# Will this change to a Trainium2 kernel pass its check?

The kernel runs 3 model parts in a row (falcon3, mt5d, qwen306) on the 8 cores of one Trainium2 chip. It is written with Tile and Bass and kept as a source tree under src/, which a build step joins into one file. The check builds it, runs it in the instruction-level simulator with the race detector on, and compares the outputs with a reference. The source before the change passes.

## The change

~~~diff
--- a/src/common/kernel.py
+++ b/src/common/kernel.py
@@ -22,5 +22,4 @@
         self.batch = [Batch(self, f"c{i}", line) for i, line in enumerate((self.A, self.A, self.G))]
         self.y0_all = nc.dram_tensor("y0_all", [256, 2048], BF16)
         self.y1_all = nc.dram_tensor("y1_all", [192, 768], BF16)
-        self.tail_all = nc.dram_tensor("tail_all", [256, 384], BF16)
 
--- a/src/falcon3/wo.py
+++ b/src/falcon3/wo.py
@@ -40,5 +40,5 @@
 def send_squares(k):
     k.x.gather(k.f.ssq_all[:], k.f.ssq[:], "R p f -> S (R p) f")
 def send_residual(k):
-    k.x.scatter(k.f.x1_own[:], k.f.x1b[:], "R p S f -> S p R f", block=True)
+    k.x.scatter(k.f.x1_own[:], k.f.x1b[:], "R p S f -> S p R f")
 
--- a/src/mt5d/attention.py
+++ b/src/mt5d/attention.py
@@ -2,6 +2,7 @@
 from src.common.arena import BF16
 from src.common.kernel import X
 from src.common.warm import warm
+from src.mt5d import out
 from src.mt5d.config import SCALE
 def scores(k, g):
     p = k.m
@@ -40,13 +41,11 @@
     p = k.m
     rows = p.rows
     turns = [turned(k, g, rows[g]) for g in range(3)]
-    b = k.bank[6]
-    for h in range(12):
+    def product(h, out):
         g, i = h // 4, h % 4
         k.P.wait(turns[g])
-        out = b[64 * (h % 2):64 * (h % 2) + 64, 32 * (h // 2):32 * (h // 2) + 32]
         for u in range(2):
             mm = k.pe.matmul(out, p.v_all[u][:, 64 * h:64 * h + 64], p.pT[g][:, u, 32 * i:32 * i + 32], start=u == 0, stop=u == 1, skip_group_check=True)
-    k.V.wait(k.P.up(mm))
-    p.mix_in = k.V.up(k.dve.tensor_copy(p.mix[:], b[:, 0:192].rearrange("p (i n) -> p i n", i=6)))
+        return mm
+    out.mix(k, (6, 0), product)
 
--- a/src/mt5d/cross.py
+++ b/src/mt5d/cross.py
@@ -2,7 +2,7 @@
 from src.common.arena import BF16
 from src.common.kernel import X
 from src.common.warm import warm
-from src.mt5d import memory
+from src.mt5d import memory, out
 from src.mt5d.config import SCALE
 def scores(k, g):
     p = k.m
@@ -23,15 +23,18 @@
     k.dve.reduce_max(m, b[0][:], X)
     ready = softmax.shift(k, m, SCALE, k.V.up(k.dve.reduce_max(m2, b[1][:, 0:128], X)), m2)
     softmax.exps(k, p.cp[g][:, 0:512], b[0][:], m, SCALE, r, ready)
-    return softmax.exps(k, p.cp[g][:, 512:640], b[1][:, 0:128], m, SCALE, r2, ready)
+    tails = p.cp[g][:, 512:640].rearrange("p (u b n) -> p b u n", u=2, b=4)
+    return softmax.exps(k, tails, b[1][:, 0:128].rearrange("p (b u n) -> p b u n", b=4, u=2), m, SCALE, r2, ready)
 def turned(k, g, rows, free):
     p = k.m
     b = k.bank[6 + g % 2].bitcast(BF16)
     k.P.wait(rows, free)
     for t in range(5):
-        full = k.pe.transpose(b[:, 128 * t:128 * t + 128], p.cp[g][:, 128 * t:128 * t + 128], k.c.ident[:])
+        k.pe.transpose(b[:, 128 * t:128 * t + 128], p.cp[g][:, 128 * t:128 * t + 128], k.c.ident[:])
+    for u in range(2):
+        full = k.pe.transpose(b[64 - 64 * u:128 - 64 * u, 640:768], p.cp[g][:, 512 + 64 * u:576 + 64 * u], k.c.ident[:])
     k.V.wait(k.P.up(full))
-    return k.V.up(k.dve.tensor_copy(p.cpT[g][:], b[:, 0:640].rearrange("p (t n) -> p t n", t=5)))
+    return k.V.up(k.dve.tensor_copy(p.cpT[g][:], b[:, 0:768].rearrange("p (t n) -> p t n", t=6)))
 def first(k):
     p = k.m
     full = [scores(k, g) for g in range(3)]
@@ -45,14 +48,12 @@
     turns = []
     for g in range(3):
         turns.append(turned(k, g, rows[g], turns[0] if g == 2 else None))
-    b = k.bank[0]
     k.P.wait(exp[0])
-    for h in range(12):
+    def product(h, out):
         g, i = h // 4, h % 4
         k.P.wait(turns[g])
-        out = b[64 * (h % 2):64 * (h % 2) + 64, 32 * (h // 2):32 * (h // 2) + 32]
-        for t in range(5):
-            mm = k.pe.matmul(out, memory.values(k, h, t), p.cpT[g][:, t, 32 * i:32 * i + 32], start=t == 0, stop=t == 4, skip_group_check=True)
-    k.A.wait(k.P.up(mm))
-    p.mix_in = k.A.up(k.act.copy(p.mix[:], b[:, 0:192].rearrange("p (i n) -> p i n", i=6)))
+        for n, (values, keys, t) in enumerate(memory.values(k, h)):
+            mm = k.pe.matmul(out, values, p.cpT[g][keys, t, 32 * i:32 * i + 32], start=n == 0, stop=n == 5, skip_group_check=True)
+        return mm
+    out.mix(k, (0, 1), product)
 
--- a/src/mt5d/load.py
+++ b/src/mt5d/load.py
@@ -19,8 +19,8 @@
         paired(k, "w" + n, "w_" + n, 3)
 def second(k):
     plain(k, "wo", "w_o", 3)
+def third(k):
     paired(k, "wcq", "w_cq", 3)
-def third(k):
     plain(k, "wco", "w_co", 3)
     paired(k, "gate", "w_gate")
     paired(k, "up", "w_up")
--- a/src/mt5d/memory.py
+++ b/src/mt5d/memory.py
@@ -31,16 +31,16 @@
     p = k.m
     k.x.gather(p.ck_all[:], p.ck[:].rearrange("p m n -> p (m n)"), "R p f -> S p R f")
     k.x.gather(p.cv_all[:], p.cv[:], "R p f -> S p R f")
-    k.x.gather(k.tail_all[:, :], p.cv2[:], "R p f -> S (R p) f")
-def tail(k):
-    p = k.m
-    k.sp.dma_start(out=p.cv_tail[:].rearrange("p (a f) -> p a f", a=2), in_=k.tail_all[:, :].rearrange("(a p) f -> p a f", a=2))
+    for u in range(2):
+        k.x.gather(p.cv_tail[u][:], p.cv2[16 * u:16 * u + 16, :], "R p f -> S (R p) f")
 def keys(k, h, lo, hi):
     m, i = h // 2, h % 2
     a, j = m // 3, m % 3
     return k.m.ck_all[64 * i:64 * i + 64, 4 * a:4 * a + 4, 160 * j + lo:160 * j + hi]
-def values(k, h, tile):
-    if tile == 4:
-        return k.m.cv_tail[:, 64 * h:64 * h + 64]
-    return k.m.cv_all[:, 4 * (h // 6) + tile, 64 * (h % 6):64 * (h % 6) + 64]
+def values(k, h):
+    a, j = h // 6, h % 6
+    dims = slice(64 * j, 64 * j + 64)
+    whole = [(k.m.cv_all[:, 4 * a + t, dims], slice(128), t) for t in range(4)]
+    rows = slice(64 * a, 64 * a + 64)
+    return whole + [(k.m.cv_tail[u][rows, dims], rows, 4 + (u ^ a)) for u in range(2)]
 
--- a/src/mt5d/out.py
+++ b/src/mt5d/out.py
@@ -1,9 +1,26 @@
 from src.common.kernel import ALU
-from src.common.products import columns
+from src.common.tokens import pairs
+def mix(k, banks, product):
+    p = k.m
+    p.mix_in = []
+    for half, (bank, line, copy) in enumerate(zip(banks, (k.A, k.V), (k.act.copy, k.dve.tensor_copy))):
+        b = k.bank[bank]
+        for h in range(6 * half, 6 * half + 6):
+            at = 32 * (h // 2 - 3 * half)
+            mm = product(h, b[64 * (h % 2):64 * (h % 2) + 64, at:at + 32])
+        line.wait(k.P.up(mm))
+        to = p.mix[:, 3 * half:3 * half + 3, :]
+        p.mix_in.append(line.up(copy(to, b[:, 0:96].rearrange("p (i n) -> p i n", i=3))))
 def add_to_x(k, name, bank):
     p = k.m
-    w = getattr(p, name)
-    k.P.wait(p.mix_in, *p.w_in[name])
-    k.V.wait(columns(k, k.bank[bank], w, p.mix, 6, 6, 32), p.x_in)
-    p.x_in = k.V.up(k.dve.tensor_tensor(p.x[:], k.bank[bank][:, 0:192].rearrange("p (i n) -> p i n", i=6), p.x[:], ALU.add))
+    w, b = getattr(p, name), k.bank[bank]
+    k.P.wait(*p.w_in[name])
+    for half in range(2):
+        k.P.wait(p.mix_in[half])
+        for i in range(6):
+            for j in range(3 * half, 3 * half + 3):
+                mm = k.pe.matmul(b[:, 32 * i:32 * i + 32], w[:, j, pairs(i)], p.mix[:, j, :], start=i == 0 and j == 0, stop=j == 5,
+                                 skip_group_check=True)
+    k.V.wait(k.P.up(mm), p.x_in)
+    p.x_in = k.V.up(k.dve.tensor_tensor(p.x[:], b[:, 0:192].rearrange("p (i n) -> p i n", i=6), p.x[:], ALU.add))
 
--- a/src/mt5d/plan.py
+++ b/src/mt5d/plan.py
@@ -16,7 +16,7 @@
         D = a.region("D")
         self.ck_all = D.take("m_ck_all", [128, 8, 480], BF16, (F_FFN, M_CROSS))
         self.cv_all = D.take("m_cv_all", [128, 8, 384], BF16, (F_FFN, M_CROSS))
-        self.cv_tail = D.take("m_cv_tail", [128, 768], BF16, (F_FFN, M_CROSS))
+        self.cv_tail = [D.take(f"m_cv_tail{u}", [128, 384], BF16, (F_FFN, M_CROSS)) for u in range(2)]
         A = a.region("A")
         for n, last in (("wq", M_QKV), ("wk", M_QKV), ("wv", M_QKV), ("wo", M_MID), ("wcq", M_MID)):
             setattr(self, n, A.take("m_" + n, [128, 6, 768], BF16, (F_FFN, last)))
@@ -48,7 +48,8 @@
         self.pT = [S.take(f"m_pT{i}", [96, 2, 128], BF16, (M_SELF, M_SELF)) for i in range(3)]
         S = a.region("S", 13, 8)
         self.cp = [S.take(f"m_cp{i}", [128, 640], BF16, (M_CROSS, M_CROSS)) for i in range(3)]
-        self.cpT = [S.take(f"m_cpT{i}", [128, 5, 128], BF16, (M_CROSS, M_CROSS)) for i in range(3)]
+        over_k = a.region("B0", 18)
+        self.cpT = [(over_k if i == 2 else S).take(f"m_cpT{i}", [128, 6, 128], BF16, (M_CROSS, M_CROSS)) for i in range(3)]
         E = a.region("E", 8, 8)
         self.hn = E.take("m_hn", [128, 6, 24], BF16, (M_CO, M_FFN))
         self.hid = E.take("m_hid", [128, 2, 192], BF16, (M_FFN, M_FFN))
--- a/src/schedule.py
+++ b/src/schedule.py
@@ -36,12 +36,11 @@
     with Section(k):
         memory.turn(k)
         memory.project(k)
-        warm(k, 4, 4)
     for t in range(2):
         with Section(k):
             if t == 0:
                 k.w.hold_sent(p.mix[1])
-                load.gate_up(k, 0)
+                load.gate_up(k, 0, "gate")
             wo.run(k, t)
         wo.send(k, t)
     with Section(k):
@@ -50,9 +49,9 @@
         warm(k, 4, 20)
     wo.send_squares(k)
     wo.send_residual(k)
-    memory.send(k)
     with Section(k):
         k.w.hold_sent(p.x1g[1])
+        load.gate_up(k, 0, "up")
         for group in (1, 2, 3):
             load.gate_up(k, group)
         load.down(k)
@@ -66,8 +65,8 @@
     with Section(k):
         k.w.hold_sent(k.f.part[0])
         m_load.first(k, "vq")
+        m_load.second(k)
         down.product(k, range(6, 13))
-    memory.tail(k)
     with Section(k):
         tables(k, LN_EXP)
         qkv.begin(k, reduce.add_up(k, 0, 4, k.V))
@@ -78,13 +77,15 @@
     with Section(k):
         qkv.keys_values(k, factor)
     qkv.send(k)
+    memory.send(k)
     with Section(k):
         k.w.hold_sent(p.k)
-        m_load.second(k)
         m_load.third(k)
         qkv.query(k, "wq", 4, factor)
         warm(k, 7, 6)
     with Section(k):
+        q_load.keys(k, 0, 8)
+        q_load.front(k)
         m_attention.first(k)
     with Section(k):
         m_attention.second(k)
@@ -95,7 +96,6 @@
         k.G.wait(p.q_in)
     down.send(k, 1)
     with Section(k):
-        q_load.keys(k, 0, 8)
         cross.first(k)
     with Section(k):
         cross.second(k)
@@ -106,12 +106,11 @@
     with Section(k):
         tables(k, GELU)
         k.w.hold_sent(p.hn)
-        q_load.front(k)
-        q_load.values(k, 0, 1)
+        q_load.values(k, 0, 8)
         reduce.add_up(k, 1, 4, k.A)
         k.turner.run(k, 7, (5, 6, 7))
     with Section(k):
-        q_load.values(k, 1, 5)
+        q_load.rest(k)
         m_ffn.run(k)
     m_ffn.send(k)
 def qwen306(k):
@@ -126,9 +125,6 @@
         reduce.rows(k, (4, 6))
     reduce.send(k)
     with Section(k):
-        k.w.hold_sent(k.m.next)
-        q_load.values(k, 5, 8)
-        q_load.rest(k)
         q_qkv.take_x(k, 4)
         warm(k, 7, 4)
         q_qkv.turn(k, *q_qkv.project(k, 5))
@@ -170,8 +166,8 @@
     m.norm = Columns(k, m_config.TILES, m_config.COLS, m_config.DIM, m.sq, m.hg, m.r)
     q.norm = Columns(k, q_config.TILES, q_config.SEQ, q_config.DIM, q.sq, q.hg, q.r)
     k.turner = cache.Turner(k)
-    into = (*f.mix_all, f.x1_all, f.ssq_all, f.x1_own, *f.part_in, m.k_all, *m.v_all, m.ck_all, m.cv_all, m.h_all, m.part_in, m.next_in, q.sum1, q.sum2)
-    k.x = Exchange(k, 22, [t[:] for t in into] + [t[:, :] for t in (k.y0_all, k.y1_all, k.tail_all)])
+    into = (*f.mix_all, f.x1_all, f.ssq_all, f.x1_own, *f.part_in, m.k_all, *m.v_all, m.ck_all, m.cv_all, *m.cv_tail, m.h_all, m.part_in, m.next_in, q.sum1, q.sum2)
+    k.x = Exchange(k, 23, [t[:] for t in into] + [t[:, :] for t in (k.y0_all, k.y1_all)])
     with tc.manual_schedule():
         falcon3(k)
         mt5d(k)
~~~

## Review

The diff moves calls between Sections in src/schedule.py and moves memory.send behind qkv.send, so the order there decides the gathers and the loads. Which calls stand in each Section from the Falcon3 part to the cross attention calls before the change?

~~~text
$ cat -n src/schedule.py | sed -n '28,107p'
28	        front.run(k, attention.start)
29	        front.own_x(k)
30	        warm(k, 7, 2)
31	        attention.first(k)
32	    attention.send(k, 0)
33	    with Section(k):
34	        attention.second(k)
35	    attention.send(k, 1)
36	    with Section(k):
37	        memory.turn(k)
38	        memory.project(k)
39	        warm(k, 4, 4)
40	    for t in range(2):
41	        with Section(k):
42	            if t == 0:
43	                k.w.hold_sent(p.mix[1])
44	                load.gate_up(k, 0)
45	            wo.run(k, t)
46	        wo.send(k, t)
47	    with Section(k):
48	        wo.squares(k)
49	        wo.residual(k)
50	        warm(k, 4, 20)
51	    wo.send_squares(k)
52	    wo.send_residual(k)
53	    memory.send(k)
54	    with Section(k):
55	        k.w.hold_sent(p.x1g[1])
56	        for group in (1, 2, 3):
57	            load.gate_up(k, group)
58	        load.down(k)
59	        m_load.first(k, "k")
60	        ffn.run(k, lambda: tables(k, SILU))
61	        down.first(k)
62	        down.product(k, (4, 5))
63	    down.send(k, 0)
64	def mt5d(k):
65	    p = k.m
66	    with Section(k):
67	        k.w.hold_sent(k.f.part[0])
68	        m_load.first(k, "vq")
69	        down.product(k, range(6, 13))
70	    memory.tail(k)
71	    with Section(k):
72	        tables(k, LN_EXP)
73	        qkv.begin(k, reduce.add_up(k, 0, 4, k.V))
74	        qkv.mask(k)
75	        down.product(k, (13,))
76	        factor = p.norm.factors(k.bank[5], p.small[0:32, 15:16])
77	        down.product(k, (14, 15))
78	    with Section(k):
79	        qkv.keys_values(k, factor)
80	    qkv.send(k)
81	    with Section(k):
82	        k.w.hold_sent(p.k)
83	        m_load.second(k)
84	        m_load.third(k)
85	        qkv.query(k, "wq", 4, factor)
86	        warm(k, 7, 6)
87	    with Section(k):
88	        m_attention.first(k)
89	    with Section(k):
90	        m_attention.second(k)
91	        out.add_to_x(k, "wo", 7)
92	        p.norm.begin(p.x[:], "mt5d_g_c", p.x_in, p.h)
93	        warm(k, 2, 3)
94	        qkv.query(k, "wcq", 1, sums=0)
95	        k.G.wait(p.q_in)
96	    down.send(k, 1)
97	    with Section(k):
98	        q_load.keys(k, 0, 8)
99	        cross.first(k)
100	    with Section(k):
101	        cross.second(k)
102	        out.add_to_x(k, "wco", 1)
103	        p.norm.begin(p.x[:], "mt5d_g_m", p.x_in)
104	        p.norm.scaled(k.bank[2], p.hn[:], (3, 3))
105	    k.x.gather(p.h_all[:], p.hn[:].rearrange("p i n -> p (i n)"), "R p f -> S p R f")
106	    with Section(k):
107	        tables(k, GELU)
~~~

Lines 87-104 list the calls: cross.second at 101, then out.add_to_x(k, "wco", 1) at 102, whose bank 1 the change keeps while mix takes banks (0, 1). From the diff's hunks in src/mt5d/cross.py: which banks do scores and the softmax use, and what stands on PE between the products and the end of second?

~~~text
$ cat -n src/mt5d/cross.py | sed -n '1,60p'
1	from src.common import softmax
2	from src.common.arena import BF16
3	from src.common.kernel import X
4	from src.common.warm import warm
5	from src.mt5d import memory
6	from src.mt5d.config import SCALE
7	def scores(k, g):
8	    p = k.m
9	    b = (k.bank[2 * g], k.bank[2 * g + 1])
10	    k.P.wait(p.q_in)
11	    for i in range(4):
12	        h = 4 * g + i
13	        half = slice(64 * (h % 2), 64 * (h % 2) + 64)
14	        for u, n in ((0, 128), (1, 32)):
15	            out = b[u][32 * i:32 * i + 32, 0:4 * n].rearrange("p (r n) -> p r n", r=4)
16	            mm = k.pe.matmul(out, p.q[half, h // 2, :], memory.keys(k, h, 128 * u, 128 * u + n), start=True, stop=True)
17	    return k.P.up(mm)
18	def exps(k, g, full):
19	    p = k.m
20	    b = (k.bank[2 * g], k.bank[2 * g + 1])
21	    m, r, m2, r2 = (p.small[:, 4 * g + i:4 * g + i + 1] for i in range(4))
22	    k.V.wait(full)
23	    k.dve.reduce_max(m, b[0][:], X)
24	    ready = softmax.shift(k, m, SCALE, k.V.up(k.dve.reduce_max(m2, b[1][:, 0:128], X)), m2)
25	    softmax.exps(k, p.cp[g][:, 0:512], b[0][:], m, SCALE, r, ready)
26	    return softmax.exps(k, p.cp[g][:, 512:640], b[1][:, 0:128], m, SCALE, r2, ready)
27	def turned(k, g, rows, free):
28	    p = k.m
29	    b = k.bank[6 + g % 2].bitcast(BF16)
30	    k.P.wait(rows, free)
31	    for t in range(5):
32	        full = k.pe.transpose(b[:, 128 * t:128 * t + 128], p.cp[g][:, 128 * t:128 * t + 128], k.c.ident[:])
33	    k.V.wait(k.P.up(full))
34	    return k.V.up(k.dve.tensor_copy(p.cpT[g][:], b[:, 0:640].rearrange("p (t n) -> p t n", t=5)))
35	def first(k):
36	    p = k.m
37	    full = [scores(k, g) for g in range(3)]
38	    p.exps = [exps(k, g, full[g]) for g in range(3)]
39	    warm(k, 7, 8)
40	def second(k):
41	    p = k.m
42	    exp = p.exps
43	    rows = [softmax.divide(k, p.cp[g][:], p.small[:, 4 * g + 1:4 * g + 2], exp[g], p.small[:, 4 * g + 3:4 * g + 4], k.A if g == 1 else None)
44	            for g in range(3)]
45	    turns = []
46	    for g in range(3):
47	        turns.append(turned(k, g, rows[g], turns[0] if g == 2 else None))
48	    b = k.bank[0]
49	    k.P.wait(exp[0])
50	    for h in range(12):
51	        g, i = h // 4, h % 4
52	        k.P.wait(turns[g])
53	        out = b[64 * (h % 2):64 * (h % 2) + 64, 32 * (h // 2):32 * (h // 2) + 32]
54	        for t in range(5):
55	            mm = k.pe.matmul(out, memory.values(k, h, t), p.cpT[g][:, t, 32 * i:32 * i + 32], start=t == 0, stop=t == 4, skip_group_check=True)
56	    k.A.wait(k.P.up(mm))
57	    p.mix_in = k.A.up(k.act.copy(p.mix[:], b[:, 0:192].rearrange("p (i n) -> p i n", i=6)))
~~~

Lines 9-17 put group g's scores into banks 2g and 2g+1, and lines 48-57 show one bank 0 and one A copy in the old mix; nothing after the products there guards bank 1. From k.P.wait and k.A.up in that file: where are Section, the lines with wait and up, columns, pairs and region defined?

~~~text
$ grep -rnE 'class |def (wait|up|columns|pairs|region|take|gate_up|warm|paired|plain|transpose|divide|hold_sent|__enter__|__exit__)\b|a\.region\(' src
src/qwen306/plan.py:3:class Plan:
src/qwen306/plan.py:6:        B = a.region("B1")
src/qwen306/plan.py:9:        self.kT = a.region("C", 16).take("q_kT", [128, 16, 512], BF16, (M_SELF, Q_ATT))
src/qwen306/plan.py:10:        C = a.region("C")
src/qwen306/plan.py:13:        self.sum1 = a.region("X").take("q_sum1", [128, 8, 128], BF16, (M_CO, Q_OUT))
src/qwen306/plan.py:14:        self.sum2 = a.region("B0", 29.5).take("q_sum2", [128, 8, 128], BF16, (M_CO, Q_OUT))
src/qwen306/plan.py:15:        A = a.region("A")
src/qwen306/plan.py:22:        E = a.region("E", 0, 8)
src/qwen306/plan.py:46:        S = a.region("S", 8, 5)
src/qwen306/cache.py:2:class Turner:
src/qwen306/load.py:1:def paired(k, name, source):
src/qwen306/load.py:5:def plain(k, name, source):
src/common/tokens.py:1:def pairs(i):
src/common/products.py:2:def plain(i):
src/common/products.py:4:def columns(k, bank, w, src, tiles, depth, tokens, how=pairs, at=0):
src/common/warm.py:1:def warm(k, bank, count):
src/common/arena.py:11:class Arena:
src/common/arena.py:29:    def region(self, name, at=0.0, size=None):
src/common/arena.py:35:class Region:
src/common/arena.py:38:    def take(self, name, shape, dtype, live):
src/common/lines.py:1:class Counter:
src/common/lines.py:5:    def up(self, ins, by=1, line=None):
src/common/lines.py:13:class Line(Counter):
src/common/lines.py:17:    def up(self, ins):
src/common/lines.py:23:    def wait(self, *marks):
src/common/lines.py:32:class Engine:
src/common/lines.py:44:class Section:
src/common/lines.py:47:    def __enter__(self):
src/common/lines.py:64:    def __exit__(self, *exc):
src/common/stream.py:3:class Stream:
src/common/stream.py:21:    def hold_sent(self, tensor):
src/common/stream.py:29:class Batch:
src/common/consts.py:16:class Consts:
src/common/consts.py:18:        region = k.arena.region("K")
src/common/exchange.py:10:class Exchange:
src/common/softmax.py:10:def divide(k, rows, total, after, other=None, line=None):
src/common/norms.py:15:class Columns:
src/common/kernel.py:10:class Kernel:
src/mt5d/plan.py:3:class Plan:
src/mt5d/plan.py:6:        D = a.region("D")
(71 lines in all)
~~~

The list names src/common/lines.py:1-64 for Counter, Line, Engine and Section, src/common/products.py:4 for columns and src/common/arena.py:11-38 for the placement. From Section and Line in that list: does wait(mark) wait for exactly the marks passed, and does Section add any order between engines?

~~~text
$ cat -n src/common/lines.py | sed -n '1,80p'
1	class Counter:
2	    def __init__(self, k, name):
3	        self.k, self.sem, self.n, self.base, self.clocks = k, k.tc.alloc_semaphore(name), 0, 0, {}
4	        k.counters.append(self)
5	    def up(self, ins, by=1, line=None):
6	        ins.then_inc(self.sem, by)
7	        self.n += by
8	        self.clocks[self.n] = dict(line.seen)
9	        return self, self.n
10	def implies(mark, other):
11	    (who, n), (c, m) = mark, other
12	    return n >= m if who is c else who.clocks[n].get(c, 0) >= m
13	class Line(Counter):
14	    def __init__(self, k, eng, name):
15	        super().__init__(k, name)
16	        self.eng, self.seen, self.name, self.open = eng, {}, name, set()
17	    def up(self, ins):
18	        mark = super().up(ins, 1, self)
19	        for touched in self.open:
20	            self.k.section.touch(mark, *touched)
21	        self.open = set()
22	        return mark
23	    def wait(self, *marks):
24	        for m in marks:
25	            if m is None:
26	                continue
27	            who, n = m
28	            if n > who.base and n > self.seen.get(who, 0):
29	                self.eng.wait_ge(who.sem, n - who.base)
30	                for c, v in (*who.clocks[n].items(), (who, n)):
31	                    self.seen[c] = max(v, self.seen.get(c, 0))
32	class Engine:
33	    def __init__(self, line):
34	        self.line = line
35	    def __getattr__(self, name):
36	        method, line = getattr(self.line.eng, name), self.line
37	        def call(*args, **kw):
38	            named = (("out" if i == 0 else "", a) for i, a in enumerate(args))
39	            for key, a in (*named, *kw.items()):
40	                if hasattr(a, "tensor"):
41	                    line.open.add((a.tensor.name, key in ("out", "accum_out")))
42	            return method(*args, **kw)
43	        return call
44	class Section:
45	    def __init__(self, k):
46	        self.k, self.done, self.last = k, {}, {}
47	    def __enter__(self):
48	        for c in self.k.counters:
49	            c.base = c.n
50	        self.body = self.k.tc.tile_critical(done=self.done)
51	        self.body.__enter__()
52	        self.k.section = self
53	        return self
54	    def touch(self, mark, name, writes):
55	        who, n = mark
56	        self.last.setdefault((name, writes), {})[who] = n
57	    def marks(self, name):
58	        found = dict(self.last.get((name, True), {}))
59	        if not (found and name in self.k.arena.constants):
60	            for who, n in self.last.get((name, False), {}).items():
61	                found[who] = max(n, found.get(who, 0))
62	        found = list(found.items())
63	        return [m for m in found if not any(implies(o, m) for o in found if o is not m)]
64	    def __exit__(self, *exc):
65	        if exc[0] is None:
66	            for c in self.k.counters:
67	                if c.n > c.base:
68	                    self.done[c.sem, c.n - c.base] = []
69	                assert not getattr(c, "open", None), f"{c.name}: no mark behind the uses of {c.open}"
70	            for name in dict.fromkeys(name for name, _ in self.last):
71	                for who, n in self.marks(name):
72	                    self.done.setdefault((who.sem, n - who.base), []).append(self.k.arena.tensors[name][:])
73	        self.k.section = None
74	        return self.body.__exit__(*exc)
~~~

Lines 23-31 emit a wait for those passed marks that are newer than the Section's entry and not yet seen, so a wait for mix_in[0] alone, A's mark, emits none for V's mix_in[1]; lines 44-74 pass the last marks on each tensor to tile_critical as done= and emit no engine wait themselves. From the diff's plan hunk: where do cv_tail, cpT2 at B0 18, ck, cv and cv2 lie, and over which phases?

~~~text
$ cat -n src/mt5d/plan.py | sed -n '1,62p'
1	from src.common.arena import BF16, F32
2	from src.common.stages import F_ATT, F_DOWN2, F_FFN, F_FFN2, F_FRONT, M_CO, M_CROSS, M_FFN, M_MID, M_OUT, M_QKV, M_SELF, Q_ATT, Q_QKV
3	class Plan:
4	    def __init__(self, a):
5	        self.w_in = {}
6	        D = a.region("D")
7	        early = (F_FRONT, F_ATT)
8	        self.mem = D.take("m_mem", [128, 2, 768], BF16, early)
9	        self.memT = D.take("m_memT", [128, 6, 160], BF16, early)
10	        self.wck = D.take("m_wck", [128, 6, 384], BF16, early)
11	        self.wcv = D.take("m_wcv", [128, 6, 384], BF16, early)
12	        X = a.region("X")
13	        self.ck = X.take("m_ck", [128, 3, 160], BF16, (F_ATT, F_FFN2))
14	        self.cv = X.take("m_cv", [128, 384], BF16, (F_ATT, F_FFN2))
15	        self.cv2 = X.take("m_cv2", [32, 384], BF16, (F_ATT, F_FFN2))
16	        D = a.region("D")
17	        self.ck_all = D.take("m_ck_all", [128, 8, 480], BF16, (F_FFN, M_CROSS))
18	        self.cv_all = D.take("m_cv_all", [128, 8, 384], BF16, (F_FFN, M_CROSS))
19	        self.cv_tail = D.take("m_cv_tail", [128, 768], BF16, (F_FFN, M_CROSS))
20	        A = a.region("A")
21	        for n, last in (("wq", M_QKV), ("wk", M_QKV), ("wv", M_QKV), ("wo", M_MID), ("wcq", M_MID)):
22	            setattr(self, n, A.take("m_" + n, [128, 6, 768], BF16, (F_FFN, last)))
23	        B = a.region("B0")
24	        self.wco = B.take("m_wco", [128, 6, 768], BF16, (F_FFN2, M_CO))
25	        self.gate = B.take("m_gate", [128, 6, 256], BF16, (F_FFN2, M_FFN))
26	        self.up = B.take("m_up", [128, 6, 256], BF16, (F_FFN2, M_FFN))
27	        self.down = B.take("m_down", [128, 2, 768], BF16, (F_FFN2, M_FFN))
28	        self.k_all = B.take("m_k_all", [128, 8, 144], BF16, (M_QKV, M_SELF))
29	        self.v_all = [B.take(f"m_v_all{u}", [96, 768], BF16, (M_QKV, M_SELF)) for u in range(2)]
30	        self.h_all = B.take("m_h_all", [128, 8, 144], BF16, (M_CO, M_FFN))
31	        self.part_in = B.take("m_part_in", [128, 8, 144], BF16, (M_FFN, Q_ATT))
32	        self.next_in = B.take("m_next_in", [128, 8, 96], BF16, (M_FFN, Q_QKV))
33	        S = a.region("S", 4, 4)
34	        live = (F_DOWN2, Q_ATT)
35	        self.x = S.take("m_x", [128, 6, 32], F32, live)
36	        self.h = S.take("m_h", [128, 6, 32], BF16, live)
37	        self.hg = S.take("m_hg", [128, 6, 32], F32, live)
38	        self.sq = S.take("m_sq", [128, 6, 32], BF16, live)
39	        self.r = S.take("m_r", [128, 32], F32, live)
40	        self.q = S.take("m_q", [128, 6, 32], BF16, live)
41	        self.mix = S.take("m_mix", [128, 6, 32], BF16, live)
42	        self.mask = S.take("m_mask", [128, 192], BF16, live)
43	        self.small = S.take("m_small", [128, 16], F32, live)
44	        S = a.region("S", 13, 8)
45	        self.k = S.take("m_k", [128, 6, 24], BF16, (M_QKV, M_SELF))
46	        self.v = S.take("m_v", [32, 768], BF16, (M_QKV, M_SELF))
47	        self.p = [S.take(f"m_p{i}", [128, 192], BF16, (M_SELF, M_SELF)) for i in range(3)]
48	        self.pT = [S.take(f"m_pT{i}", [96, 2, 128], BF16, (M_SELF, M_SELF)) for i in range(3)]
49	        S = a.region("S", 13, 8)
50	        self.cp = [S.take(f"m_cp{i}", [128, 640], BF16, (M_CROSS, M_CROSS)) for i in range(3)]
51	        self.cpT = [S.take(f"m_cpT{i}", [128, 5, 128], BF16, (M_CROSS, M_CROSS)) for i in range(3)]
52	        E = a.region("E", 8, 8)
53	        self.hn = E.take("m_hn", [128, 6, 24], BF16, (M_CO, M_FFN))
54	        self.hid = E.take("m_hid", [128, 2, 192], BF16, (M_FFN, M_FFN))
55	        self.g = [E.take(f"m_g{i}", [128, 192], F32, (M_FFN, M_FFN)) for i in range(2)]
56	        self.part = E.take("m_part", [128, 8, 6, 24], BF16, (M_FFN, Q_ATT))
57	        self.next = E.take("m_next", [128, 6, 16], BF16, (M_FFN, Q_ATT))
58	        self.y1T = E.take("m_y1T", [128, 6, 24], BF16, (M_OUT, Q_ATT))
59	        self.y1r = E.take("m_y1r", [24, 768], BF16, (M_OUT, Q_ATT))
~~~

Lines 12-15 keep ck, cv and cv2 in X until F_FFN2, yet the diff sends them after qkv.send; cpT2 lies over m_k_all if 9216 + 3 * 3072 = 18432 bytes (18 KiB) end before line 28's tile. From a.region and take there: does the arena place tiles by phase, and how does it order two tiles on the same bytes or a use past the phase?

~~~text
$ cat -n src/common/arena.py | sed -n '1,65p'
1	from concourse import mybir
2	KIB = 1024
3	REGIONS = {"K": 7, "A": 48, "B0": 32, "B1": 32, "C": 32, "D": 15, "E": 18, "S": 21, "X": 2.5}
4	F32, BF16 = mybir.dt.float32, mybir.dt.bfloat16
5	SIZE = {F32: 4, BF16: 2}
6	def row_bytes(shape, dtype):
7	    size = SIZE[dtype]
8	    for n in shape[1:]:
9	        size *= n
10	    return size
11	class Arena:
12	    def __init__(self, nc):
13	        self.nc, self.total = nc, int(sum(REGIONS.values()) * KIB)
14	        self.base = -(-nc._sbuf_addr_for_side(None) // 32) * 32
15	        self.slab = nc.alloc_sbuf_tensor("slab", [128, self.total], mybir.dt.uint8)
16	        self.taken, self.constants = [], set()
17	        self.bank = [nc.alloc_psum_tensor(f"bank{i}", [128, 512], F32) for i in range(8)]
18	        self.tensors = {b.name: b for b in self.bank}
19	    def place(self, name, shape, dtype, at, live):
20	        end = at + row_bytes(shape, dtype)
21	        assert at % 32 == 0 and end <= self.total, (name, at, end)
22	        for other, lo, hi, span in self.taken:
23	            apart = at >= hi or end <= lo or live[0] > span[1] or span[0] > live[1]
24	            assert apart, f"{name} {at}..{end} {live} meets {other} {lo}..{hi} {span}"
25	        self.taken.append((name, at, end, live))
26	        t = self.nc.alloc_sbuf_tensor_at(name, list(shape), dtype, offset=self.base + at)
27	        self.tensors[t.name] = t
28	        return t
29	    def region(self, name, at=0.0, size=None):
30	        names = list(REGIONS)
31	        start = int(sum(REGIONS[n] for n in names[:names.index(name)]) * KIB)
32	        end = start + int(REGIONS[name] * KIB)
33	        at = start + int(at * KIB)
34	        return Region(self, at, end if size is None else at + int(size * KIB))
35	class Region:
36	    def __init__(self, arena, at, end):
37	        self.arena, self.at, self.end = arena, at, end
38	    def take(self, name, shape, dtype, live):
39	        t = self.arena.place(name, shape, dtype, self.at, live)
40	        self.at += -(-row_bytes(shape, dtype) // 32) * 32
41	        assert self.at <= self.end, f"{name}: region over by {self.at - self.end}"
42	        return t
~~~

From a.region("X") in src/mt5d/plan.py: which other plan takes bytes of X?

~~~text
$ grep -rnE 'region\("(X|B0|S)"|\bX\.take|F_FFN2|M_QKV =|F_FRONT.*=|range\(|REGIONS' src
src/schedule.py:40:    for t in range(2):
src/schedule.py:69:        down.product(k, range(6, 13))
src/schedule.py:105:    k.x.gather(p.h_all[:], p.hn[:].rearrange("p i n -> p (i n)"), "R p f -> S p R f")
src/qwen306/plan.py:2:from src.common.stages import F_FFN2, M_CO, M_SELF, Q_ATT, Q_FFN, Q_OUT, Q_QKV
src/qwen306/plan.py:7:        self.v_past = B.take("q_v_past", [128, 16, 4, 128], BF16, (F_FFN2 + 1, Q_ATT))
src/qwen306/plan.py:8:        self.k_rows = B.take("q_k_rows", [128, 16, 4, 128], BF16, (F_FFN2 + 1, Q_QKV))
src/qwen306/plan.py:13:        self.sum1 = a.region("X").take("q_sum1", [128, 8, 128], BF16, (M_CO, Q_OUT))
src/qwen306/plan.py:14:        self.sum2 = a.region("B0", 29.5).take("q_sum2", [128, 8, 128], BF16, (M_CO, Q_OUT))
src/qwen306/plan.py:42:        self.part = [E.take(f"q_part{i}", [128, 128], BF16, live) for i in range(2)]
src/qwen306/plan.py:46:        S = a.region("S", 8, 5)
src/qwen306/attention.py:9:    new = k.P.up(k.pe.matmul(n[:, 0:16], p.qrow[:].rearrange("p j n -> p (j n)"), p.k[:], start=True, stop=True))
src/qwen306/attention.py:10:    for i in range(4):
src/qwen306/attention.py:11:        for j in range(4):
src/qwen306/attention.py:20:    m, m2, r, r2 = (p.small[:, i:i + 1] for i in range(4))
src/qwen306/attention.py:33:    for t in range(4):
src/qwen306/attention.py:36:    k.dve.tensor_copy(p.pT[0:16, 4, :].rearrange("p (j n) -> p j n", j=4), b[0:16, 512:640].rearrange("p (j n) -> p j n", j=4)[:, :, 0:8])
src/qwen306/attention.py:37:    turned = k.V.up(k.dve.tensor_copy(p.pT[:, 0:4, :].rearrange("p t (j n) -> p t j n", j=4),
src/qwen306/attention.py:38:                                      b[:, 0:512].rearrange("p (t j n) -> p t j n", t=4, j=4)[:, :, :, 0:8]))
src/qwen306/attention.py:42:    for i in range(16):
src/qwen306/attention.py:44:        for t in range(4):
src/qwen306/attention.py:47:    p.mix_in = k.V.up(k.dve.tensor_copy(p.mix[:], o[:, 0:32].rearrange("p (b g) -> p g b", g=2)))
src/qwen306/ffn.py:15:    return k.V.up(k.dve.tensor_tensor(out[:], b[:, 0:128].rearrange("p (i n) -> p i n", i=8), p.x[:], ALU.add))
src/qwen306/ffn.py:23:    scaled = k.V.up(k.dve.tensor_tensor(p.g[:].rearrange("p i (m n) -> p (i m) n", n=16), b[:, 0:96].rearrange("p (m n) -> p m n", n=16), wide, ALU.mult))
src/qwen306/ffn.py:27:    return k.V.up(k.dve.tensor_tensor(p.hid[:].rearrange("p m n -> p (m n)"), p.act[:], p.g[:, 1, :], ALU.mult))
src/qwen306/ffn.py:31:    for h in range(2):
src/qwen306/ffn.py:33:        for i in range(4):
src/qwen306/ffn.py:37:        dst = p.y2r[:, 512 * h:512 * h + 512].rearrange("p (c n m) -> p c m n", c=2, m=2)
src/qwen306/ffn.py:38:        line.up(copy(dst, b[0:16, 0:512].rearrange("p (c m n) -> p c m n", c=2, m=2)))
src/qwen306/cache.py:7:        for i in range(count):
src/qwen306/cache.py:12:            for t in range(4):
src/qwen306/load.py:3:    src = k.ins["qwen306_" + source].rearrange("(c p m) n -> p c (m n)", p=128, m=2)
src/qwen306/load.py:4:    k.q.w_in[name] = [k.w.load(dst, dst[:].rearrange("p (c m) n -> p c (m n)", m=2), src)]
src/qwen306/load.py:7:    k.q.w_in[name] = [k.w.load(dst, dst[:], k.ins["qwen306_" + source].rearrange("(k p) n -> p k n", p=128))]
src/qwen306/load.py:10:    src = k.ins[source].rearrange("b o (p t) d -> p (b o) (t d)", p=128)
src/qwen306/load.py:11:    for h in range(lo, hi):
src/qwen306/load.py:12:        mark = k.w.load(dst, dst[:, 2 * h:2 * h + 2].rearrange("p b t d -> p b (t d)"), src[:, 2 * h:2 * h + 2, :])
src/qwen306/qkv.py:8:    first = k.V.up(k.dve.tensor_copy(p.x0[:, 0:6, :], b[:, 0:96].rearrange("p (i n) -> p i n", i=6)))
src/qwen306/qkv.py:27:    for j in range(8):
src/qwen306/qkv.py:46:    sums = k.V.up(k.dve.tensor_tensor(p.ur[:].rearrange(three, h=3), n[:, 0:48].rearrange(three, h=3), wide, ALU.add))
src/qwen306/qkv.py:55:    for g in range(2):
(235 lines in all)
~~~

Arena lines 18-32 check the labelled phases but add no waits; X holds 960 + 768 + 768 = 2496 of 2560 bytes, with q_sum1 from M_CO; the cut list did not show region starts or phase order. From src/qwen306/plan.py:6-22: do tiles that the moved q_load.front and q_load.keys may fill lie over wo or wcq, which the later attention Section still needs?

~~~text
$ cat -n src/qwen306/plan.py | sed -n '1,48p'
1	from src.common.arena import BF16, F32
2	from src.common.stages import F_FFN2, M_CO, M_SELF, Q_ATT, Q_FFN, Q_OUT, Q_QKV
3	class Plan:
4	    def __init__(self, a):
5	        self.w_in = {}
6	        B = a.region("B1")
7	        self.v_past = B.take("q_v_past", [128, 16, 4, 128], BF16, (F_FFN2 + 1, Q_ATT))
8	        self.k_rows = B.take("q_k_rows", [128, 16, 4, 128], BF16, (F_FFN2 + 1, Q_QKV))
9	        self.kT = a.region("C", 16).take("q_kT", [128, 16, 512], BF16, (M_SELF, Q_ATT))
10	        C = a.region("C")
11	        self.gate = C.take("q_gate", [128, 8, 384], BF16, (M_SELF, Q_FFN))
12	        self.up = C.take("q_up", [128, 8, 384], BF16, (M_SELF, Q_FFN))
13	        self.sum1 = a.region("X").take("q_sum1", [128, 8, 128], BF16, (M_CO, Q_OUT))
14	        self.sum2 = a.region("B0", 29.5).take("q_sum2", [128, 8, 128], BF16, (M_CO, Q_OUT))
15	        A = a.region("A")
16	        late = (M_SELF, Q_OUT)
17	        self.wq = A.take("q_wq", [128, 8, 256], BF16, late)
18	        self.wk = A.take("q_wk", [128, 8, 128], BF16, late)
19	        self.wv = A.take("q_wv", [128, 8, 128], BF16, late)
20	        self.wo = A.take("q_wo", [128, 2, 1024], BF16, late)
21	        self.down = A.take("q_down", [128, 3, 1024], BF16, late)
22	        E = a.region("E", 0, 8)
23	        live = (M_CO, Q_OUT)
24	        self.qpad = E.take("q_qpad", [128, 16, 32], BF16, live)
25	        self.qrow = E.take("q_qrow", [128, 4, 32], BF16, live)
26	        self.x = E.take("q_x", [128, 8, 16], F32, live)
27	        self.x0 = E.take("q_x0", [128, 8, 16], BF16, live)
28	        self.h = E.take("q_h", [128, 8, 16], BF16, live)
29	        self.hg = E.take("q_hg", [128, 8, 16], F32, live)
30	        self.sq = E.take("q_sq", [128, 8, 16], BF16, live)
31	        self.r = E.take("q_r", [128, 16], F32, live)
32	        self.col = E.take("q_col", [16, 1], F32, live)
33	        self.u, self.usq, self.ur, self.t = (E.take("q_" + n, [128, 48], F32, live) for n in ("u", "usq", "ur", "t"))
34	        self.q = E.take("q_q", [128, 16, 2], BF16, live)
35	        self.k = E.take("q_k", [128, 16], BF16, live)
36	        self.v = E.take("q_v", [16, 128], BF16, live)
37	        self.s2 = E.take("q_s2", [128, 16], F32, live)
38	        self.small = E.take("q_small", [128, 8], F32, live)
39	        self.p = E.take("q_p", [128, 528], BF16, live)
40	        self.pT = E.take("q_pT", [128, 5, 32], BF16, live)
41	        self.mix = E.take("q_mix", [128, 2, 16], BF16, live)
42	        self.part = [E.take(f"q_part{i}", [128, 128], BF16, live) for i in range(2)]
43	        self.g = E.take("q_g", [128, 2, 48], F32, live)
44	        self.act = E.take("q_act", [128, 48], F32, live)
45	        self.hid = E.take("q_hid", [128, 3, 16], BF16, live)
46	        S = a.region("S", 8, 5)
47	        self.y2T = S.take("q_y2T", [128, 8, 16], BF16, (Q_FFN, Q_OUT))
48	        self.y2r = S.take("q_y2r", [16, 1024], BF16, (Q_FFN, Q_OUT))
~~~

Lines 15-21 put the q weights at A 0 to 4096 + 2048 + 2048 + 4096 + 6144 = 18432 bytes, over m_wq and m_wk (9216 each), not over m_wo or m_wcq. From load, hold_sent and Batch in the diff's Sections and the class list: what waits ahead of a load?

~~~text
$ cat -n src/common/stream.py | sed -n '1,60p'
1	from src.common.lines import Counter
2	DEPTH = 6
3	class Stream:
4	    def __init__(self, k):
5	        self.k, self.line = k, k.S
6	        self.slots = [Counter(k, f"w{i}") for i in range(DEPTH)]
7	        self.depth, self.marks, self.held = 4, [], []
8	    def load(self, tensor, dst, src):
9	        slot = self.slots[len(self.marks) % DEPTH]
10	        self.line.wait((slot, slot.n))
11	        if len(self.marks) >= self.depth:
12	            self.line.wait(self.marks[-self.depth])
13	        mark = slot.up(self.line.eng.dma_start(out=dst, in_=src), 16, self.line)
14	        self.marks.append(mark)
15	        for touched in ((tensor.name, True), *self.held):
16	            self.k.section.touch(mark, *touched)
17	        self.held = []
18	        return mark
19	    def hold(self, *marks):
20	        self.line.wait(*marks)
21	    def hold_sent(self, tensor):
22	        sp = self.line.eng
23	        sp.clobber_nop([sp.lower_ap(tensor[:])])
24	        self.held.append((tensor.name, True))
25	    def hold_for(self, *tensors):
26	        sp = self.line.eng
27	        sp.keepalive_nop([sp.lower_ap(t[:]) for t in tensors])
28	        self.held += [(t.name, False) for t in tensors]
29	class Batch:
30	    def __init__(self, k, name, line):
31	        self.k, self.count, self.tensors, self.line = k, Counter(k, name), set(), line
32	    def load(self, tensor, dst, src):
33	        self.count.up(self.line.eng.dma_start(out=dst, in_=src), 16, self.line)
34	        self.tensors.add(tensor.name)
35	    def close(self):
36	        mark = (self.count, self.count.n)
37	        for name in self.tensors:
38	            self.k.section.touch(mark, name, True)
39	        return mark
~~~

Lines 8-24: a load waits for its slot and for the mark 4 loads back, hold_sent issues a clobber_nop for its tensor on the S line, and hold waits for the marks it is given; load itself names no PE or V mark. From Exchange(k, 23, ...) in the diff: do the two new gathers fit its count?

~~~text
$ cat -n src/common/exchange.py | sed -n '1,75p'
1	from concourse import mybir
2	from concourse.libnrt import ArmIdentity, get_dma_mask_from_physical
3	ARMS = 128
4	def core_of(arm, rank):
5	    first = int(arm) - int(arm) % 8
6	    chip = [ArmIdentity(first + q, n=ARMS) for q in range(8)]
7	    return next(a.pa for a in chip if a.logical % 8 == rank)
8	def route(arm, source, target):
9	    return get_dma_mask_from_physical(core_of(arm, source).phys, core_of(arm, target).phys)
10	class Exchange:
11	    def __init__(self, k, sems, shared):
12	        self.tc = k.tc
13	        self.block = k.tc.collective(replica_groups=[list(range(8))], sems=sems, shared_outs=shared)
14	        self.cc = self.block.__enter__()
15	        self.free = list(self.cc.sems)
16	    def send(self, dst, src, block, **pattern):
17	        sem = self.free.pop(0)
18	        inc = self.cc.remote_dma_broadcast_einops(dst, src, remote_sem=sem, **pattern)
19	        self.cc.wait_inc(sem, inc, acquire=[dst], block_collective=block)
20	    def gather(self, dst, src, pattern, block=False):
21	        self.send(dst, src, block, repeat=pattern)
22	    def scatter(self, dst, src, pattern, block=False):
23	        self.send(dst, src, block, rearrange=pattern)
24	    def to_first(self, dst, slot, src):
25	        sem = self.free.pop(0)
26	        for arm in self.tc.SwitchCoreId([mybir.EngineType.Pool], n=ARMS):
27	            rank, target = arm.logical % 8, core_of(arm, 0)
28	            self.cc.remote_dma(slot(rank), src, remote_sem=sem, pid=target.pnc, routing_id=target.rid,
29	                               dma_engine_mask=route(arm, rank, 0))
30	            if rank == 0:
31	                self.cc.wait_inc(sem, sum(route(arm, r, 0).bit_count() for r in range(8)), acquire=[dst])
32	    def close(self):
33	        self.block.__exit__(None, None, None)
~~~

Lines 16-19 take one semaphore per send, so one tail gather becoming two raises the old total by 1, as 22 to 23 does; what block_collective orders was not shown. From load.gate_up(k, 0, "gate") in the diff: does gate_up accept that argument?

~~~text
$ grep -rnE 'gate_up|"gate"|w_in|block=True|names|x1_own' src/falcon3
src/falcon3/reduce.py:8:    x1 = p.x1_own[:].rearrange("p r f -> p (r f)")[:, 32 * lo:32 * hi]
src/falcon3/front.py:61:    k.P.wait(p.w_in[name][h])
src/falcon3/front.py:70:    k.P.wait(p.w_in["v"][h])
src/falcon3/plan.py:14:        self.gate, self.up = ([r.take(f"f_{n}{g}", [128, 4, 1024], BF16, (F_FRONT, F_FFN)) for g in range(4)] for r, n in zip(B, ("gate", "up")))
src/falcon3/plan.py:19:        self.x1_own = E.take("f_x1_own", [128, 8, 64], BF16, (F_WO2, M_SELF))
src/falcon3/ffn.py:16:def gate_up(k, m, group, which=(0, 1)):
src/falcon3/ffn.py:46:                gate_up(k, m, group, (i,))
src/falcon3/ffn.py:53:        gate_up(k, 7, group)
src/falcon3/ffn.py:57:            mm = gate_up(k, m, group)
src/falcon3/load.py:11:    p.w_in = {"q": [], "k": [], "v": []}
src/falcon3/load.py:12:    for names in ("qk", "v"):
src/falcon3/load.py:14:            for n in names:
src/falcon3/load.py:17:                p.w_in[n].append(k.w.load(w, w[:, 8 * h:8 * h + 8, :], src[:, 8 * h:8 * h + 8, :]))
src/falcon3/load.py:31:def gate_up(k, group, which="gate up"):
src/falcon3/wo.py:43:    k.x.scatter(k.f.x1_own[:], k.f.x1b[:], "R p S f -> S p R f", block=True)
~~~

src/falcon3/load.py:31 takes which="gate up", so the extra argument is accepted; those lines did not show who waits for the gate and up loads. From block_collective in src/common/exchange.py:19 and the PSUM bank 1 conflict: where in the library does the flag stand, and does the race check cover PSUM?

~~~text
$ grep -rnE 'block_collective|[Rr]ace.*(psum|PSUM)|(psum|PSUM).*[Rr]ace|race_detect' lib/concourse
(library or docs, not printed)
~~~

The grep pointed to lib/concourse/open_sends.py:656, which names the blocking wait as one remedy in a message; what the flag orders and whether the race check covers PSUM were not shown, so both stay open. The verdict asks whether PE's unguarded write of bank 1 is reported: cross mix copies bank 1 on V, while add_to_x starts there after w_in and A's mark mix_in[0].

## Verdict

1. The change splits the mix into two banks and two copies (A, then V), starts the output product after the first copy, packs the cross tails and moves loads and sends.
2. Before, cross.py:48-57 used bank 0 and one A copy. add_to_x waited for that mark before any product.
3. Now cross.second calls mix with banks (0, 1). V waits for PE's second mark and reads bank 1, columns 0:96. schedule.py:102 still passes bank 1 to add_to_x. There PE waits for w_in and mix_in[0], A's copy of bank 0, then writes bank 1, columns 0:192. mix_in[1] comes only at half 1. lines.py:23-31 waits just for the marks passed; both calls share one Section, and the Section class emits no engine wait between them. Nothing orders V's read before PE's writes. Self attention uses banks (6, 0) and output bank 7, so it lacks this conflict.
4. Placement: cpT2 starts at B0 18432, on m_k_all, whose phase ends before M_CROSS; the q weights end at A 18432, before m_wo and m_wcq. Phases alone are no waits.
5. Tail order agrees: key rows u, b, n and the swapped t = 5 match values. gate_up takes the new argument; one added send matches 23.
6. Open: removing block=True may be refused by lib/concourse/open_sends.py; the later memory.send and loads were not followed completely. The bank 1 race weighs most.

Forecast: data race.

## The check

~~~text
tile_stack_falcon3_mt5d_qwen306.py: 41 modules, 1683 lines
E   concourse.bass_interp.WorkerRaceCondition: Worker process crashed during simulation: 2 (exit code 1), 3 (exit code 1), 7 (exit code 1), 8 (exit code 1)
E   Worker 2 raised bass_rust.PsumBankConflict: PSUM bank conflict (core 1): DVE READ(bank1) and the earlier PE WRITE(bank1) both use PSUM bank 1, partitions 0-31, and nothing orders them: the earlier instruction is PE instruction #1063 and engine DVE is only synchronized with PE instructions through #1051. Two engines may not access one 2048-byte PSUM bank within the same 32-partition quadrant at the same time, reads included and whether or not their bytes overlap (here partitions 0-127 on PE and 0-127 on DVE): the bank is one single-ported RAM per partition and the hardware does not arbitrate. On trn2 the NEFF runs to completion and NRT reports TRAINIUM_NC_ERROR_TYPE_PSUM_COLLISION (NRT_EXEC_COMPLETED_WITH_ERR, code 1004), a colliding read can return corrupted data and a colliding Activation or DVE write is mostly dropped; measured for every pairing of a PE write, an Activation read or write and a DVE read or write in one block, clean across quadrants and across banks. Order the two with a semaphore wait, or put them on different banks. (neuron-cc's scheduler fences such pairs, in 
E   Prior Instruction I-2180 :  PE Matmult out=[dt.float32@bank1_set+96:[[512, 128], [1, 32]]] in=[dt.bfloat16@timed_kernel/m_mix_202_set+64:[[192, 128], [1, 32]], dt.bfloat16@timed_kernel/m_wco_186_set+1793:[[4608, 128], [2, 128]]] start_tensor_calc=False stop_tensor_calc=False tile_size=(128, 128) tile_position=(0, 0)  layer=timed_kernel
E   Current Instruction I-2167 : DVE TensorCopy wait:S[pe]>=92 out=[dt.bfloat16@timed_kernel/m_mix_202_set+96:[[192, 128], [1, 96]]] in=[dt.float32@bank1_set:[[512, 128], [1, 96]]]  update:S[dve]++1 layer=timed_kernel
E   Prior WRITE AP: PhysicalAccessPattern(ap=[[512, 128], [1, 32]], offset=96, dtype=dt.float32, dynamic_ap_info=None, memref='bank1', memsetref='bank1_set', shape_register=None, bass_ap=None)
E   Current READ AP: PhysicalAccessPattern(ap=[[512, 128], [1, 96]], offset=0, dtype=dt.float32, dynamic_ap_info=None, memref='bank1', memsetref='bank1_set', shape_register=None, bass_ap=None)
E   Prior Instruction Traceback:
E     File "test_sim_stack_falcon3_mt5d_qwen306.py", line 1161, in test_tile_stack_falcon3_mt5d_qwen306
E       _rtest()
E     File "test_sim_stack_falcon3_mt5d_qwen306.py", line 867, in test_tile_stack_falcon3_mt5d_qwen306
E       _ret = tile_stack_falcon3_mt5d_qwen306_kernel(tc, ins, outs)
E     File "src/main.py:6, in tile_stack_falcon3_mt5d_qwen306_kernel
E       schedule__run(tc, ins, outs)
E     File "src/schedule.py:173, in schedule__run
E       schedule__mt5d(k)
E     File "src/schedule.py:102, in schedule__mt5d
E       mt5d_out__add_to_x(k, "wco", 1)
E     File "src/mt5d/out.py:22, in mt5d_out__add_to_x
E       mm = k.pe.matmul(b[:, 32 * i:32 * i + 32], w[:, j, common_tokens__pairs(i)], p.mix[:, j, :], start=i == 0 and j == 0, stop=j == 5,
E     File "src/common/lines.py:42, in call
E       return method(*args, **kw)
E   Current Instruction Traceback:
E     File "test_sim_stack_falcon3_mt5d_qwen306.py", line 1161, in test_tile_stack_falcon3_mt5d_qwen306
E       _rtest()
E     File "test_sim_stack_falcon3_mt5d_qwen306.py", line 867, in test_tile_stack_falcon3_mt5d_qwen306
E       _ret = tile_stack_falcon3_mt5d_qwen306_kernel(tc, ins, outs)
E     File "src/main.py:6, in tile_stack_falcon3_mt5d_qwen306_kernel
E       schedule__run(tc, ins, outs)
E     File "src/schedule.py:173, in schedule__run
E       schedule__mt5d(k)
E     File "src/schedule.py:101, in schedule__mt5d
E       mt5d_cross__second(k)
E     File "src/mt5d/cross.py:58, in mt5d_cross__second
E       mt5d_out__mix(k, (0, 1), product)
E     File "src/mt5d/out.py:13, in mt5d_out__mix
E       p.mix_in.append(line.up(copy(to, b[:, 0:96].rearrange("p (i n) -> p i n", i=3))))
E     File "src/common/lines.py:42, in call
E       return method(*args, **kw)
E   (The other workers' errors are in this exception's `raised`, and on stderr.)
1 failed
~~~

## Finding the cause

The check answered the verdict's question: PsumBankConflict on bank 1 between PE #1063 from src/mt5d/out.py:22 and the V copy from out.py:13, so the race check covers PSUM. The message names two remedies: a semaphore wait or different banks. From the wait on rows[g] before turned: which marks does softmax.divide wait for, so that group 1's or group 2's score banks are free?

~~~text
$ cat -n src/common/softmax.py | sed -n '1,40p'
1	from src.common.kernel import ACT, ALU
2	def shift(k, m, scale, after, other=None):
3	    k.V.wait(after)
4	    if other is None:
5	        return k.V.up(k.dve.tensor_scalar(m, m, -scale, None, ALU.mult))
6	    return k.V.up(k.dve.tensor_scalar(m, m, other, -scale, ALU.max, ALU.mult))
7	def exps(k, out, rows, m, scale, total, after):
8	    k.A.wait(after)
9	    return k.A.up(k.act.activation(out, rows, ACT.Exp, bias=m, scale=scale, accum_out=total))
10	def divide(k, rows, total, after, other=None, line=None):
11	    k.V.wait(after)
12	    if other is not None:
13	        k.V.wait(k.V.up(k.dve.tensor_tensor(total, total, other, ALU.add)))
14	    inverse = k.V.up(k.dve.reciprocal(total, total))
15	    if line is k.A:
16	        k.A.wait(inverse)
17	        return k.A.up(k.act.activation(rows, rows, ACT.Copy, scale=total))
18	    k.V.wait(inverse)
19	    return k.V.up(k.dve.tensor_scalar(rows, rows, total, None, ALU.mult))
~~~

One remedy is an output bank that neither mix nor the norm nor warm uses at that time; schedule.py:103-104 call p.norm.begin after the product and scaled with bank 2. From the class Columns that the earlier list named in src/common/norms.py: which banks do begin, factors and scaled use, and behind which marks?

~~~text
$ cat -n src/common/norms.py | sed -n '1,60p'
1	from src.common.kernel import ACT, ALU
2	from src.common.warm import warm
3	def rsqrt(k, out, total, dim, after):
4	    k.A.wait(after)
5	    k.A.wait(k.A.up(k.act.activation(out, total, ACT.Ln, bias=k.c.eps[0:out.shape[0], :], scale=1.0 / dim)))
6	    return k.A.up(k.act.activation(out, out, ACT.Exp, scale=-0.5))
7	def across(k, out, col, diag, bank, t, after):
8	    c = k.c
9	    k.V.wait(after)
10	    d = k.V.up(k.dve.tensor_scalar(diag[:, t, :], c.ident_f[:], col, None, ALU.mult))
11	    k.P.wait(d)
12	    mm = k.P.up(k.pe.matmul(bank[:, 0:128], c.ones_f[:], diag[:, t, :], start=True, stop=True))
13	    k.A.wait(mm)
14	    return k.A.up(k.act.copy(out, bank[:, 0:128]))
15	class Columns:
16	    def __init__(self, k, tiles, tokens, dim, sq, gained, factor):
17	        self.k, self.tiles, self.tokens, self.dim = k, tiles, tokens, dim
18	        self.sq, self.gained, self.factor, self.read = sq, gained, factor, None
19	    def begin(self, x, gain, after, out=None):
20	        k = self.k
21	        r = self.tiles // 2
22	        out = self.gained if out is None else out
23	        k.V.wait(after)
24	        wide = k.c.col(gain).unsqueeze(3).to_broadcast([128, r, 2, self.tokens])
25	        split = "p (r m) n -> p r m n"
26	        self.ready = k.V.up(k.dve.tensor_tensor(out[:].rearrange(split, m=2), x.rearrange(split, m=2), wide, ALU.mult))
27	        k.A.wait(after, self.read)
28	        self.squares = k.A.up(k.act.activation(self.sq[:], x, ACT.Square))
29	    def sums(self, bank, column=None):
30	        k, n = self.k, self.tokens
31	        k.P.wait(self.squares)
32	        for i in range(self.tiles):
33	            mm = k.pe.matmul(bank[:, 0:n], k.c.ones[:], self.sq[:, i, :], start=i == 0, stop=i == self.tiles - 1)
34	        if column is not None:
35	            for i in range(self.tiles):
36	                mm = k.pe.matmul(bank[0:n, 64:65], self.sq[:, i, :], k.c.ones[:, 0:1], start=False, stop=i == self.tiles - 1, skip_group_check=True)
37	        self.read = k.P.up(mm)
38	        return self.read
39	    def factors(self, bank, column=None):
40	        k, n = self.k, self.tokens
41	        mark = self.sums(bank, column)
42	        done = rsqrt(k, self.factor[:], bank[:, 0:n], self.dim, mark)
43	        if column is not None:
44	            done = rsqrt(k, column, bank[0:n, 64:65], self.dim, mark)
45	        return done
46	    def scaled(self, bank, out, warming):
47	        k = self.k
48	        warm(k, *warming)
49	        factor = self.factors(bank)
50	        m = out.shape[2]
51	        k.V.wait(factor, self.ready)
52	        wide = self.factor[:, 0:m].unsqueeze(1).to_broadcast([128, self.tiles, m])
53	        return k.V.up(k.dve.tensor_tensor(out, self.gained[:, :, 0:m], wide, ALU.mult))
~~~

Softmax lines 8-19 make rows[1] follow exp[1], freeing bank 2 before turned(1); norms.py:27-31 make the sums in bank 2 wait for squares, hence for x_in; warm gets 3, likely a bank. From columns, which the change replaced in add_to_x: does the old code set start once per bank, so that stale scores in bank 2 cannot enter the sum?

~~~text
$ cat -n src/common/products.py | sed -n '1,15p'
1	from src.common.tokens import pairs
2	def plain(i):
3	    return slice(128 * i, 128 * i + 128)
4	def columns(k, bank, w, src, tiles, depth, tokens, how=pairs, at=0):
5	    for i in range(tiles):
6	        for j in range(depth):
7	            mm = k.pe.matmul(bank[:, at + tokens * i:at + tokens * i + tokens], w[:, j, how(i)], src[:, j, :],
8	                             start=at == 0 and i == 0 and j == 0, stop=j == depth - 1, skip_group_check=True)
9	    return k.P.up(mm)
10	def added(k, bank, parts, width, last=None):
11	    for s in range(8):
12	        mm = k.pe.matmul(bank[:, 0:width], k.c.ident[:], parts(s), start=s == 0, stop=s == 7 and last is None)
13	    if last is not None:
14	        mm = k.pe.matmul(bank[:, 0:width], k.c.ident[:], last, start=False, stop=True)
15	    return k.P.up(mm)
~~~

From the calls warm(k, *warming) at norms.py:48 and (3, 3) at schedule.py:104, with warm named in src/common/warm.py:1: which bank does warm write and does it wait for anything, so that bank 2 stays untouched?

~~~text
$ cat -n src/common/warm.py | sed -n '1,10p'
1	def warm(k, bank, count):
2	    k.P.wait(k.c.zero_in)
3	    for _ in range(count):
4	        mm = k.pe.matmul(k.bank[bank][:], k.c.zero[:, 0:128], k.c.zero[:], start=True, stop=True)
5	    return k.P.up(mm)
~~~

products.py:7-8 set start once per bank exactly as add_to_x does now, and warm.py:4 writes the whole bank passed, here 3, so bank 3 is unsuitable and bank 2 is untouched by it. The patch gives the wco product bank 2. Does the check then pass, or name another conflict that the first error hid?

The message names PsumBankConflict on bank 1: PE #1063, a product of add_to_x at src/mt5d/out.py:22 called from src/schedule.py:102, writes bank 1 from float offset 96, while DVE reads columns 0:96 for the copy at out.py:13, and DVE is synchronized with PE only through #1051. The cross hunk's out.mix(k, (0, 1), product) puts the second half in bank 1, which line 102 still uses as output. add_to_x starts its first half after mix_in[0], A's copy of bank 0; the V mark mix_in[1] is awaited only before the second half. Bank 2 held group 1 scores; softmax.divide lets rows[1] follow exp[1], and turned waits for rows[1] before the mix products on PE. The norm's sums at bank 2 wait for squares, which follow p.x_in.

~~~diff
--- a/src/schedule.py
+++ b/src/schedule.py
@@ -99,7 +99,7 @@
         cross.first(k)
     with Section(k):
         cross.second(k)
-        out.add_to_x(k, "wco", 1)
+        out.add_to_x(k, "wco", 2)
         p.norm.begin(p.x[:], "mt5d_g_m", p.x_in)
         p.norm.scaled(k.bank[2], p.hn[:], (3, 3))
     k.x.gather(p.h_all[:], p.hn[:].rearrange("p i n -> p (i n)"), "R p f -> S p R f")
~~~

The check likely passes: the V copy reads bank 1 while PE writes bank 2, and the first output half still starts after A's copy alone. An error hidden behind the first one, such as from the removed block or the later memory.send, remains possible.

~~~text
tile_stack_falcon3_mt5d_qwen306.py: 41 modules, 1683 lines
Relative error of output 0 in the simulator: 4.502e-03
Relative error of output 1 in the simulator: 7.207e-03
Relative error of output 2 in the simulator: 7.350e-03
1 passed
~~~

## Why

In cross.second, out.mix(k, (0, 1), product) has V copy columns 0:96 of PSUM bank 1 into p.mix, while src/schedule.py:102 still passed bank 1 to add_to_x. There PE starts its first half after mix_in[0], A's copy of bank 0, and writes bank 1 before it waits for mix_in[1], V's mark. The check raised PsumBankConflict: DVE was synchronized with PE only through #1051, and PE #1063 wrote bank 1. That write starts at float offset 96, beside the columns copied; the message counts the bank, not the bytes. Changing just that argument to 2 made the check pass, with out.py unchanged.

In the source before the change and in the version that passed, the wco product wrote a bank that no mix copy of cross.second read; in the failing one its first half shared bank 1 with V's copy, unordered.

Read before the verdict: src/schedule.py:28-107, src/mt5d/cross.py:1-60, src/common/lines.py:1-80, src/mt5d/plan.py:1-62, src/common/arena.py:1-65, src/qwen306/plan.py:1-48, src/common/stream.py:1-60, src/common/exchange.py:1-75.
